# Will this change to a Trainium2 kernel pass its check?

The kernel runs 3 model parts in a row (sana, mpt1b, qwenmoe) on the 8 cores of one Trainium2 chip. It is written with Tile and Bass and kept as a source tree under src/, which a build step joins into one file. The check builds it, runs it in the instruction-level simulator with the race detector on, and compares the outputs with a reference. The source before the change passes.

## The change

~~~diff
--- a/src/sana/order.py
+++ b/src/sana/order.py
@@ -68,16 +68,14 @@
     project.turn_query(k, 2)
     mix.attend(k, 2)
     project.turn_query(k, 3)
-    up.prepare(k)
     mix.turn(k, 2)
     mix.attend(k, 3)
-    up.finish(k)
     mix.turn(k, 3)
     ln_mid.put_means(k)
     next_mid.share_means(k)
 def mlp(k):
     acts.use(k, acts.GELU)
-    pe.warm(k, 26, 5)
+    pe.warm(k, 26, 3)
     out.step(k, 0)
     out.step(k, 1)
     ln_mid.turn(k, 0)
@@ -88,8 +86,10 @@
     out.step(k, 3)
     ln_mid.turn(k, 2)
     out.share(k, 2)
+    up.prepare(k)
     ln_mid.turn(k, 3)
     out.share(k, 3)
+    up.finish(k)
     ln_mid.root(k, 0)
     up.step(k, 0)
     ln_mid.root(k, 1)
~~~

## Review

The change moves up.prepare and up.finish from the attention part into mlp and lowers one argument of pe.warm from 5 to 3. This look asks in which order mlp runs its steps.

~~~text
$ cat -n src/sana/order.py | sed -n '78,138p'
78	def mlp(k):
79	    acts.use(k, acts.GELU)
80	    pe.warm(k, 26, 5)
81	    out.step(k, 0)
82	    out.step(k, 1)
83	    ln_mid.turn(k, 0)
84	    out.share(k, 0)
85	    out.step(k, 2)
86	    ln_mid.turn(k, 1)
87	    out.share(k, 1)
88	    out.step(k, 3)
89	    ln_mid.turn(k, 2)
90	    out.share(k, 2)
91	    ln_mid.turn(k, 3)
92	    out.share(k, 3)
93	    ln_mid.root(k, 0)
94	    up.step(k, 0)
95	    ln_mid.root(k, 1)
96	    up.step(k, 1)
97	    up.turn(k, 0)
98	    ln_mid.root(k, 2)
99	    up.turn(k, 1)
100	    up.step(k, 2)
101	    ln_mid.root(k, 3)
102	    up.turn(k, 2)
103	    pe.warm(k, 8, 5)
104	    up.step(k, 3)
105	    up.turn(k, 3)
106	    alibi.make(k)
107	    acts.use(k, acts.LOG_EXP)
108	    pe.warm(k, 24, 5)
109	    down.step(k, 0)
110	    pe.warm(k, 10, 5)
111	    for t in range(1, 4):
112	        down.step(k, t)
~~~

The change names up.prepare and up.finish as parts of the up module, whose source is not yet printed. This look asks what these two functions read, write and wait for in src/sana/up.py.

~~~text
$ cat -n src/sana/up.py | sed -n '1,80p'
1	from src.common.arena import SIDE
2	from src.common.exchange import wait
3	from src.common.kit import ACT, ALU, P
4	from src.common.outbox import post, turn_out
5	from src.common.pe import chain
6	from src.common.stream import filled
7	from src.sana.config import B_M, B_UP, BIAS, BLOCKS, BROW_PARTS, CHUNKS, COLS, F_UP, UP
8	from src.sana.dense import product
9	from src.sana.plan import COL_PARTS, COL_RESTS
10	def clear(k):
11	    k.nc.vector.memset(k.buf["hidR"][:], 0.0)
12	def prepare(k):
13	    nc, b, w = k.nc, k.buf, k.buf["sana.wup"]
14	    nc.vector.tensor_copy(b["bcol"][:], b["cols"][:, B_M : B_M + CHUNKS]).then_inc(k.sem("bcol"), 1)
15	    nc.tensor.wait_ge(k.sem("bcol"), 1)
16	    nc.tensor.wait_ge(filled(k, "sana.wup"), 16 * COL_PARTS)
17	    nc.tensor.wait_ge(k.sem("rest.sana.wup"), 16 * COL_RESTS)
18	    nc.tensor.wait_ge(k.free[SIDE], BIAS)
19	    bank = k.bank[SIDE][:, 0:COLS]
20	    for j in range(CHUNKS):
21	        g = j % 4
22	        row = b["bcol"][:, j : j + 1].to_broadcast([P, 32])
23	        last = nc.tensor.matmul(bank[32 * g : 32 * g + 32, :], row, w[:, j, :], start=j < 4, stop=j + 4 >= CHUNKS)
24	    last.then_inc(k.full[SIDE], 1)
25	    high, low = b["bpart"][:, 0, :], b["bpart"][:, 1, :]
26	    nc.scalar.wait_ge(k.full[SIDE], BIAS + 1)
27	    nc.scalar.activation(high, bank, ACT.Identity, scale=1 / 32).then_inc(k.sem("up_p"), 1)
28	    nc.vector.wait_ge(k.sem("up_p"), 1)
29	    nc.vector.scalar_tensor_tensor(low, bank, 1 / 32, high, ALU.mult, ALU.subtract).then_inc(k.free[SIDE], 1)
30	def finish(k):
31	    nc, b = k.nc, k.buf
32	    nc.tensor.wait_ge(k.sem("brow"), 16 * BROW_PARTS)
33	    nc.tensor.wait_ge(k.free[SIDE], BIAS + 1)
34	    pairs = [(b["ones"][:, :], b["bpart"][:, j, :]) for j in range(2)]
35	    pairs.append((b["ones"][0:1, :], b["brow"][0:1, B_UP : B_UP + COLS]))
36	    chain(nc, k.bank[SIDE][:, 0:COLS], pairs).then_inc(k.full[SIDE], 1)
37	    nc.scalar.wait_ge(k.full[SIDE], BIAS + 2)
38	    nc.scalar.copy(b["bvec"][:], k.bank[SIDE][:, 0:COLS]).then_inc(k.free[SIDE], 1)
39	def step(k, t):
40	    nc, b, n = k.nc, k.buf, UP + t
41	    wait(k, nc.tensor, "h2", t)
42	    acc = product(k, n, t, "h2T", "sana.wup", COL_PARTS)
43	    ut = b["ut"][:, t % 2, :]
44	    nc.vector.wait_ge(k.sem("mid_p"), t + 1)
45	    if t >= 2:
46	        nc.vector.wait_ge(k.sem("up_h"), t - 1)
47	    nc.vector.wait_ge(k.full[n % 4], n // 4 + 1)
48	    nc.vector.scalar_tensor_tensor(ut, acc, b["midr"][:, t : t + 1], b["bvec"][:], ALU.mult, ALU.add).then_inc(k.free[n % 4], 1)
49	    if t >= 2:
50	        m = F_UP[t - 2]
51	        nc.scalar.wait_ge(k.full[4 + m % 3], m // 3 + 1)
52	    nc.scalar.wait_ge(k.free[n % 4], n // 4 + 1)
53	    nc.scalar.activation(b["hs"][:, t % 2, 0:COLS], ut, ACT.Gelu_apprx_tanh).then_inc(k.sem("up_h"), 1)
54	def turn(k, t):
55	    nc, b = k.nc, k.buf
56	    m = F_UP[t]
57	    nc.tensor.wait_ge(k.sem("up_h"), t + 1)
58	    bank = turn_out(k, m, b["hs"][:, t % 2, :], BLOCKS)
59	    nc.vector.wait_ge(k.full[4 + m % 3], m // 3 + 1)
60	    nc.vector.tensor_copy(b["hidO"][:, t, :], bank[:, 0:256])
61	    nc.vector.tensor_copy(b["hidR"][0:24, t, :], bank[0:24, 256:384]).then_inc(k.free[4 + m % 3], 1)
62	    k.pool.wait_ge(k.free[4 + m % 3], m // 3 + 1)
63	    post(k, b["hidT"], b["hidO"], b["hidR"], "hid", t)
~~~

up.prepare waits free[SIDE] at BIAS and full[SIDE] at BIAS + 1 while up.finish waits full[SIDE] at BIAS + 2. The module src/sana/config.py is where up.py imports BIAS, UP and F_UP from. This look asks which counts those names stand for.

~~~text
$ cat -n src/sana/config.py | sed -n '1,80p'
1	TILES = 4
2	DIM = 2240
3	CHUNKS = 18
4	HEADS, HEAD_COLS = 9, 288
5	REPEATED = 64
6	COLS = 280
7	GROUPS = ((0, 128), (1, 128), (2, 32))
8	BLOCKS = (128, 128, 24)
9	ROWS = (1, 2, 3, 0)
10	KV, QUERY, MIX, OUT, UP, DOWN, ACC_END = 0, 8, 12, 16, 20, 24, 28
11	LN_IN, F_QUERY, F_MIX, F_MID, F_UP, FLIP_END = 0, (12, 14, 16, 17), (13, 15, 18, 19), (20, 21, 22, 23), (24, 25, 26, 27), 28
12	STATE, BIAS, SIDE_END = 2, 3, 5
13	G_A, B_A, G_M, B_M = 0, 18, 36, 39
14	B_UP, B_DOWN, BROW = 0, 280, 560
15	BROW_PARTS = 2
16	ONES = 64
~~~

The change also lowers the third argument of pe.warm from 5 to 3 at line 80 of src/sana/order.py. This look asks what pe.warm does with that argument in src/common/pe.py.

~~~text
$ cat -n src/common/pe.py | sed -n '1,60p'
1	from src.common.arena import SIDE
2	def chain(nc, out, pairs, first=True, close=True):
3	    for i, (lhsT, rhs) in enumerate(pairs):
4	        last = nc.tensor.matmul(out, lhsT, rhs, start=first and i == 0, stop=close and i == len(pairs) - 1)
5	    return last
6	def flip_by_products(nc, bank, blocks, ident):
7	    for j, block in enumerate(blocks):
8	        rows, w = block.shape[0], block.shape[1]
9	        last = nc.tensor.matmul(bank[0:w, 128 * j : 128 * j + rows], block, ident[0:rows, 0:rows], start=True, stop=True)
10	    return last
11	def flip(nc, bank, blocks, ident, pitch=128):
12	    for j, block in enumerate(blocks):
13	        rows, w = block.shape[0], block.shape[1]
14	        last = nc.tensor.transpose(bank[0:w, j * pitch : j * pitch + rows], block, ident[0:rows, 0:rows])
15	    return last
16	def warm(k, n, uses):
17	    k.nc.tensor.wait_ge(k.free[SIDE], uses)
18	    for _ in range(n):
19	        k.nc.tensor.matmul(k.bank[SIDE][:, 0:128], k.buf["ident"][:], k.buf["ident"][:], start=True, stop=True)
~~~

BIAS is 3, pe.warm waits free[SIDE] for its argument, and the lines of up.py show bcol, bpart, bvec and cols among the tiles that prepare and finish touch. Open hazards: shared bytes of these tiles, bank SIDE with warm, tensor and scalar queue order, early reads of bvec. This look asks what src/sana/plan.py places beside them.

~~~text
$ cat -n src/sana/plan.py | sed -n '1,80p'
1	import concourse.bass as bass
2	from src.common.kit import BF, F32, P
3	from src.common.stream import wide
4	from src.sana.config import BROW, CHUNKS, COLS, DIM, HEAD_COLS, ONES, REPEATED, TILES
5	CORE = ("core_a", "core_b", "hbm")
6	SHARDS = {
7	    "sana_w_o": (None, CORE), "sana_b_o": (CORE,), "sana_g_m": (CORE,),
8	    "sana_w_mup": (None, CORE), "sana_b_mup": (CORE,), "sana_w_mdown": (None, CORE), "sana_b_mdown": (CORE,),
9	}
10	BUFFERS = {
11	    "x": ("c", 0, (P, TILES, DIM), BF),
12	    "h": ("a", 0, (P, TILES, CHUNKS, P), BF),
13	    "mixT": ("b", 0, (P, TILES, CHUNKS, P), BF),
14	    "h2T": ("a", 0, (P, TILES, CHUNKS, P), BF),
15	    "hidT": ("b", 0, (P, TILES, CHUNKS, P), BF),
16	    **{f"y0_{t}": ("c", 4480 * t, (P, 8, COLS), BF) for t in range(TILES - 1)},
17	    "brow": ("keep", 1408, (1, BROW), BF),
18	    "bo": ("keep", 2560, (P, COLS), BF),
19	    "xres": ("keep", 4832, (P, TILES, COLS), BF),
20	    "x1": ("keep", 7072, (P, TILES, COLS), F32),
21	    "lnst": ("keep", 11552, (P, TILES, 5, 6), F32),
22	    "lnmv": ("keep", 12032, (P, TILES, 2), F32),
23	    "lntmp": ("keep", 12064, (P, TILES), F32),
24	    "lnr": ("keep", 12096, (P, TILES), F32),
25	    "midst": ("keep", 12128, (P, TILES, 1, 6), F32),
26	    "midgot": ("keep", 12224, (P, TILES, 8, 6), F32),
27	    "midmv": ("keep", 12992, (P, TILES, 2), F32),
28	    "midtmp": ("keep", 13024, (P, TILES), F32),
29	    "midr": ("keep", 13056, (P, TILES), F32),
30	    "midmean": ("keep", 1024, (P, TILES), F32),
31	    "mid0": ("keep", 1056, (P, TILES), F32),
32	    "bvec": ("work", 30464, (P, COLS), F32),
33	    "ut": ("work", 31584, (P, 2, COLS), F32),
34	    "midwg": ("work", 33824, (P, 8, 19), F32),
35	    "midws": ("work", 34432, (P, 19), F32),
36	    "midwm": ("work", 34528, (P, 19), F32),
37	    "midwb": ("work", 34624, (P, 19), F32),
38	    "bcol": ("work", 30208, (P, CHUNKS), BF),
39	    "bpart": ("work", 31584, (P, 2, COLS), BF),
40	    "kt": ("work", 0, (P, TILES, HEAD_COLS), BF),
41	    "vt": ("work", 2304, (P, TILES, HEAD_COLS), BF),
42	    "qs": ("work", 4608, (P, 2, HEAD_COLS), BF),
43	    "qT": ("work", 5760, (P, 3, TILES * P), BF),
44	    "saug": ("work", 8832, (P, 3, 132), BF),
45	    "den": ("work", 9632, (P, 2, 3, 4), F32),
46	    "rec": ("work", 9728, (P, 2, 3, 4), F32),
47	    "ms": ("work", 9824, (P, 2, HEAD_COLS), BF),
48	    "mixO": ("work", 10976, (P, TILES, 256), BF),
49	    "mixR": ("work", 13024, (32, TILES, P), BF),
50	    "zs": ("work", 14048, (P, 2, HEAD_COLS), BF),
51	    "h2O": ("work", 15200, (P, TILES, 256), BF),
52	    "h2R": ("work", 17248, (32, TILES, P), BF),
53	    "hs": ("work", 18272, (P, 2, HEAD_COLS), BF),
54	    "hidO": ("work", 19424, (P, TILES, 256), BF),
55	    "hidR": ("work", 21472, (32, TILES, P), BF),
56	    "ys": ("work", 22496, (P, TILES, COLS), BF),
57	}
58	def out_rows(k, t):
59	    return k.buf[f"y0_{t}"][:] if t < TILES - 1 else k.buf["x"][:, t, :].rearrange("p (r c) -> p r c", r=8)
60	def first_column(engine, core):
61	    first = core * HEAD_COLS - ((core + 1) >> 3) * REPEATED
62	    return engine.snap(first.with_bounds(min_val=0, max_val=DIM - HEAD_COLS))
63	def _heads(k, source, bias):
64	    def parts(slot):
65	        cols = bass.ds(k.head0, HEAD_COLS)
66	        rows = source[0:2176, cols].rearrange("(k p) c -> p k c", p=P)
67	        last = [(slot[0:ONES, 17, :], source[2176:DIM, cols]), (slot[ONES : ONES + 1, 17, :], bias[cols].unsqueeze(0))]
68	        return [(slot[:, 0:17, :], rows), *last]
69	    return parts
70	def clear_chunks(k):
71	    v, b = k.nc.vector, k.buf
72	    for name in ("sana.wk", "sana.wv", "sana.wq"):
73	        v.memset(b[name][ONES:P, 17, :], 0.0)
74	    v.memset(b["sana.wo"][0:REPEATED, 14, :], 0.0)
75	    for name in ("sana.wup", "sana.wdown"):
76	        v.memset(b[name][96:P, 17, :], 0.0)
77	    v.memset(b["h"][ONES:P, :, 17, :], 0.0).then_inc(k.sem("chunks"), 1)
78	    v.wait_ge(k.sem("chunks"), 1)
79	    v.memset(b["h"][ONES : ONES + 1, :, 17, :], 1.0).then_inc(k.sem("chunks"), 1)
80	def _by_core(source, rows):
~~~

In mlp, ln_mid.turn, ln_mid.root and out.share stand around the new place of up.prepare and up.finish. This look asks what src/sana/ln_mid.py does on each engine and with which waits.

~~~text
$ cat -n src/sana/ln_mid.py | sed -n '1,80p'
1	from src.common import ln_cols
2	from src.common.kit import ALU
3	from src.common.outbox import post
4	from src.common.stream import filled
5	from src.sana.config import BLOCKS, COLS, DIM, F_MID, G_M
6	from src.sana.plan import OUT_PARTS, OUT_RESTS
7	NORM = ln_cols.ColumnNorm("mid", 0, 0, 0, COLS, DIM, F_MID, BLOCKS, G_M)
8	def clear(k):
9	    k.nc.vector.memset(k.buf["h2R"][:], 0.0)
10	def share_means(k):
11	    k.nc.vector.wait_ge(filled(k, "sana.wo"), 16 * OUT_PARTS)
12	    k.nc.vector.wait_ge(k.sem("rest.sana.wo"), 16 * OUT_RESTS)
13	    k.nc.vector.wait_ge(k.sem("bo"), 16)
14	    ln_cols.share_means(k, NORM, "sana.wo", "bo")
15	def put_means(k):
16	    b = k.buf
17	    ln_cols.put_means(k, NORM, "sana.wo")
18	    bias = b["midwm"][:, 18:19]
19	    k.nc.vector.tensor_scalar(b["mid0"][:], b["lnmv"][:, :, 0], bias, None, ALU.add).then_inc(k.sem("mid_0"), 1)
20	def turn(k, t):
21	    b = k.buf
22	    ln_cols.turn(k, NORM, t, b["zs"], b["h2O"][:, t, :], b["h2R"][0 : BLOCKS[2], t, :])
23	    post(k, b["h2T"], b["h2O"], b["h2R"], "h2", t)
24	def root(k, t):
25	    ln_cols.root(k, NORM, t)
~~~

Lines 32 and 39 of src/sana/plan.py put bvec directly before ut and bpart on the first bytes of ut; src/sana/up.py line 48 reads bvec on vector with no wait for free[SIDE] at 5, which pe.warm gave tensor before. The main hazard is a bvec read without order. This look asks who increments mid_p in src/common/ln_cols.py.

~~~text
$ cat -n src/common/ln_cols.py | sed -n '1,80p'
1	from dataclasses import dataclass
2	from src.common.consts import EPS
3	from src.common.exchange import arrival, gather_rows
4	from src.common.kit import ACT, ALU, AX
5	from src.common.norm import inverse_root_on_pool, stats
6	from src.common.outbox import turn_out
7	@dataclass(frozen=True)
8	class ColumnNorm:
9	    tag: str
10	    tiles: int
11	    sums: int
12	    means: int
13	    cols: int
14	    width: int
15	    flips: tuple
16	    blocks: tuple
17	    gain: int
18	def share_means(k, s, weight, rows=None):
19	    nc, b, sem = k.nc, k.buf, k.sem("mid_w")
20	    sums, chunks = b[s.tag + "ws"], b[weight].shape[1]
21	    nc.vector.tensor_reduce(sums[:, 0:chunks], b[weight][:, :, 0 : s.cols], AX.X, ALU.add).then_inc(sem, 1)
22	    if rows is not None:
23	        nc.vector.tensor_reduce(sums[:, chunks : chunks + 1], b[rows][:], AX.X, ALU.add).then_inc(sem, 1)
24	    k.pool.wait_ge(sem, s.sums + (1 if rows is None else 2))
25	    gather_rows(k, b[s.tag + "wg"][:], sums[:], arrival(k, s.tag + "w", 0))
26	def put_means(k, s, weight):
27	    nc, b, sem = k.nc, k.buf, k.sem("mid_m")
28	    mean, back, w = b[s.tag + "wm"], b[s.tag + "wb"], b[weight]
29	    chunks = w.shape[1]
30	    high, low = w[:, :, s.cols], w[:, :, s.cols + 1]
31	    nc.vector.wait_ge(arrival(k, s.tag + "w", 0), 16)
32	    nc.vector.tensor_reduce(back[:], b[s.tag + "wg"][:].rearrange("p r c -> p c r"), AX.X, ALU.add).then_inc(sem, 1)
33	    nc.vector.wait_ge(sem, s.means + 1)
34	    nc.vector.tensor_scalar(mean[:], back[:], 1.0 / s.width, None, ALU.mult).then_inc(sem, 1)
35	    nc.vector.wait_ge(sem, s.means + 2)
36	    nc.vector.tensor_copy(high, mean[:, 0:chunks]).then_inc(sem, 1)
37	    nc.vector.wait_ge(sem, s.means + 3)
38	    nc.vector.tensor_copy(back[:, 0:chunks], high).then_inc(sem, 1)
39	    nc.vector.wait_ge(sem, s.means + 4)
40	    nc.vector.tensor_tensor(low, mean[:, 0:chunks], back[:, 0:chunks], op=ALU.subtract).then_inc(sem, 1)
41	def center(k, s, i, n, acc, before, first, x1, z):
42	    nc, b = k.nc, k.buf
43	    mean = b[s.tag + "mean"][:, i : i + 1]
44	    nc.vector.wait_ge(k.full[n % 4], n // 4 + 1)
45	    nc.vector.tensor_reduce(mean, acc[:, s.cols : s.cols + 2], AX.X, ALU.add).then_inc(k.sem("mid_c"), 1)
46	    nc.vector.tensor_tensor(x1, acc[:, 0 : s.cols], before, op=ALU.add).then_inc(k.free[n % 4], 1)
47	    if i >= 2:
48	        m = s.flips[i - 2]
49	        nc.vector.wait_ge(k.full[4 + m % 3], m // 3 + 1)
50	    nc.vector.wait_ge(k.sem("mid_c"), s.tiles + i + 1)
51	    nc.vector.wait_ge(k.free[n % 4], n // 4 + 1)
52	    nc.vector.tensor_scalar(z[:, i % 2, 0 : s.cols], x1, mean, first, ALU.subtract, ALU.subtract).then_inc(k.sem("mid_z"), 1)
53	def share(k, s, i, x1):
54	    nc, b, sem = k.nc, k.buf, k.sem("mid_s")
55	    stats(nc, b[s.tag + "st"][:, i], x1, s.cols).then_inc(sem, 1)
56	    k.pool.wait_ge(sem, s.tiles + i + 1)
57	    gather_rows(k, b[s.tag + "got"][:, i], b[s.tag + "st"][:, i, 0, :], arrival(k, s.tag, i))
58	def turn(k, s, i, z, main, rest=None):
59	    nc, m = k.nc, s.flips[i]
60	    nc.tensor.wait_ge(k.sem("mid_z"), s.tiles + i + 1)
61	    bank = turn_out(k, m, z[:, i % 2, :], s.blocks)
62	    nc.scalar.wait_ge(k.full[4 + m % 3], m // 3 + 1)
63	    for g, w in enumerate(s.blocks):
64	        out = main[:, 128 * g : 128 * g + 128] if g < 2 else rest
65	        gain = k.buf["cols"][0:w, s.gain + g : s.gain + g + 1]
66	        last = nc.scalar.activation(out, bank[0:w, 128 * g : 128 * g + 128], ACT.Identity, scale=gain)
67	    last.then_inc(k.free[4 + m % 3], 1)
68	    k.pool.wait_ge(k.free[4 + m % 3], m // 3 + 1)
69	def root(k, s, i):
70	    nc, b, v = k.nc, k.buf, k.sem("mid_v")
71	    mv, square = b[s.tag + "mv"], b[s.tag + "tmp"][:, i : i + 1]
72	    nc.vector.wait_ge(arrival(k, s.tag, i), 16)
73	    nc.vector.bn_aggr(mv[:, i, :], b[s.tag + "got"][:, i].rearrange("p r s -> p (r s)")).then_inc(v, 1)
74	    nc.vector.wait_ge(v, 2 * (s.tiles + i) + 1)
75	    nc.vector.tensor_scalar(square, mv[:, i, 1:2], EPS[0], None, ALU.add).then_inc(v, 1)
76	    k.pool.wait_ge(v, 2 * (s.tiles + i) + 2)
77	    inverse_root_on_pool(k, b[s.tag + "r"][:, i : i + 1], square).then_inc(k.sem("mid_p"), 1)
~~~

The product call at src/sana/up.py line 42 gives the count that vector then awaits. This look asks which waits src/sana/dense.py has.

~~~text
$ cat -n src/sana/dense.py | sed -n '1,40p'
1	from src.common.kit import P
2	from src.common.pe import chain
3	from src.common.stream import filled
4	from src.sana.config import BROW_PARTS, CHUNKS, COLS
5	from src.sana.plan import COL_RESTS, OUT_RESTS
6	def product(k, n, t, source, weight, parts, bias=None, repeated=False):
7	    nc, b = k.nc, k.buf
8	    x, w = b[source], b[weight]
9	    nc.tensor.wait_ge(filled(k, weight), 16 * parts)
10	    nc.tensor.wait_ge(k.sem("rest." + weight), 16 * (OUT_RESTS if repeated else COL_RESTS))
11	    nc.tensor.wait_ge(k.free[n % 4], n // 4)
12	    pairs = [(x[:, t, c, :], w[:, c, :]) for c in range(CHUNKS)]
13	    if bias is not None:
14	        nc.tensor.wait_ge(k.sem("brow"), 16 * BROW_PARTS)
15	        pairs.append((b["ones"][0:1, :], b["brow"][0:1, bias : bias + COLS]))
16	    acc = k.bank[n % 4][:, 0 : w.shape[2]]
17	    chain(nc, acc, pairs).then_inc(k.full[n % 4], 1)
18	    return acc
19	def load_rows(k):
20	    row, at = k.buf["brow"], 0
21	    for name in ("sana_b_mup", "sana_b_mdown"):
22	        k.nc.gpsimd.dma_start(out=row[0:1, at : at + COLS], in_=k.ins[name][:].unsqueeze(0)).then_inc(k.sem("brow"), 16)
23	        at += COLS
24	    source = k.ins["sana_b_o"][:].unsqueeze(0).to_broadcast([P, COLS])
25	    k.nc.gpsimd.dma_start(out=k.buf["bo"][:], in_=source).then_inc(k.sem("bo"), 16)
~~~

src/common/ln_cols.py lines 69 to 77 show mid_p coming from pool with no scalar work, and src/sana/dense.py lines 9 to 11 do not await free[SIDE]. The hazard on bvec stays open. The names k.nc, k.pool and k.sem come from a kit object whose behaviour is not yet read. This look asks whether src/common/kit.py adds any ordering of its own between engines.

~~~text
$ cat -n src/common/kit.py | sed -n '1,80p'
1	from concourse import mybir
2	from src.common.section import Named
3	BF = mybir.dt.bfloat16
4	F32 = mybir.dt.float32
5	ALU = mybir.AluOpType
6	ACT = mybir.ActivationFunctionType
7	AX = mybir.AxisListType
8	P = 128
9	CORES = 8
10	class Kit:
11	    def __init__(self, tc, ins, outs):
12	        self.tc, self.nc = tc, tc.nc
13	        self.ins, self.outs = ins, outs
14	        self.buf = Named()
15	        self.table = {}
16	        self.sems = {}
17	        self.sent = 0
18	    @property
19	    def bank(self):
20	        return _Banks(self.buf)
21	    def sem(self, name):
22	        if name not in self.sems:
23	            self.sems[name] = self.tc.alloc_semaphore(name)
24	        return self.sems[name]
25	class _Banks:
26	    def __init__(self, buf):
27	        self.buf = buf
28	    def __getitem__(self, b):
29	        return self.buf[f"bank{b}"]
~~~

src/common/kit.py shows no ordering of its own, but its buffers come from Named in src/common/section.py. The bvec hazard remains open. This look asks whether src/common/section.py lets Tile order accesses inside a layer.

~~~text
$ cat -n src/common/section.py | sed -n '1,80p'
1	from contextlib import contextmanager
2	class Named(dict):
3	    used = ()
4	    def __getitem__(self, name):
5	        if self.used is not None and name not in self.used:
6	            self.used = (*self.used, name)
7	        return super().__getitem__(name)
8	@contextmanager
9	def section(k, name):
10	    k.end, k.finished = k.sem("done." + name), []
11	    k.buf.used = ()
12	    done = {}
13	    with k.tc.tile_critical(name=name, done=done):
14	        yield
15	        finish(k, [n for n in k.buf.used if not any(n in names for names in k.finished)])
16	        k.pool.emit()
17	        for count, names in enumerate(k.finished, 1):
18	            done[(k.end, count)] = [k.buf[n][:] for n in names]
19	def finish(k, names):
20	    k.finished.append(list(names))
21	    k.pool.nop().then_inc(k.end, 1)
~~~

src/common/section.py line 13 opens a tile_critical, and the bvec read at src/sana/up.py line 48 turns on what that means for order. This look asks whether docs/ states that accesses inside tile_critical need own semaphores.

~~~text
$ grep -rnE 'tile_critical|[Rr]ace detect|data race|happens-before' docs
(library or docs, not printed)
~~~

docs/trainium-docs/programming-models/02-tile.md, line 118, says that in the body of such a section Tile does not make one instruction wait for another. mid_p comes from ln_cols.py line 77. This look asks which engine runs inverse_root_on_pool and what it waits for in src/common/norm.py.

~~~text
$ cat -n src/common/norm.py | sed -n '1,40p'
1	from src.common.kit import ACT, ALU
2	def stats(nc, out, rows, width):
3	    for c in range(rows.shape[1] // width):
4	        last = nc.vector.bn_stats(out[:, c, :], rows[:, c * width : (c + 1) * width])
5	    return last
6	def inverse_root(nc, out, scratch, var, eps, sem, count):
7	    nc.scalar.activation(scratch, var, ACT.Ln, bias=eps).then_inc(sem, 1)
8	    nc.scalar.wait_ge(sem, count + 1)
9	    nc.scalar.activation(out, scratch, ACT.Exp, scale=-0.5).then_inc(sem, 1)
10	def inverse_root_on_pool(k, out, square):
11	    half = k.buf["eps"][0 : square.shape[0], 2:3]
12	    return k.pool.tensor_tensor(out, square, half, op=ALU.pow)
~~~

src/common/norm.py lines 10 to 12 run the root on the pool queue without a wait of their own, and no pool wait up to the root of tile 0 follows the scalar copy into bvec, so mid_p at tile 0 carries no scalar completion of bvec. The detector's exact SBUF rule was not read. What does the check report for the read of bvec at src/sana/up.py line 48?

## Verdict

1. The change moves up.prepare and up.finish into mlp and lowers the first warm there from free[SIDE] at 5 to 3.
2. Before: scalar copies bank SIDE into bvec and increments free[SIDE] to 5 (up.py 38). pe.warm(k, 26, 5) made tensor wait for 5 (pe.py 17) ahead of the product whose full count vector awaits (up.py 47), so bvec was ordered.
3. Now: that warm waits for 3, before finish. Between finish and up.step(k, 0) stands ln_mid.root(k, 0) alone: vector and pool work (ln_cols.py 69-77, norm.py 10-12). Tensor waits for h2 tile 0 (up.py 41), weights and free[0] (dense.py 9-11). Vector waits for mid_p and full[0]. None follows the scalar copy. The next wait for 5 is order.py 103, after up.step(k, 2). Within the body of the critical section that section.py 13 opens, Tile does not make one instruction wait for another.
4. Bank SIDE: warm and the products share tensor order; up.py 26, 28, 33 and 37 order the readers. Closed.
5. Bytes: bpart shares 31584 with ut; step 0's write follows finish's products through full[0]. Closed.
6. The heaviest risk fires: vector reads bvec unordered with the scalar write. Values likely right in time, but the detector likely reports it.

Forecast: data race.

## The check

~~~text
tile_stack_sana_mpt1b_qwenmoe.py: 46 modules, 1911 lines
E   concourse.bass_interp.WorkerRaceCondition: Worker process crashed during simulation: 2 (exit code 1), 4 (exit code 1), 5 (exit code 1), 7 (exit code 1)
E   Worker 2 raised bass_rust.RaceCondition: Single-core race (core 1)
E   READ(timed_kernel/bvec_125) without proper synchronization with prior op WRITE(timed_kernel/bvec_125) which is Activation instruction #86, but this READ is only synchronized with Activation instructions through #85.
E   Prior Instruction I-1284 : ACT TensorCopy wait:S[full7]>=5 out=[dt.float32@timed_kernel/bvec_125_set:[[280, 128], [1, 280]]] in=[dt.float32@bank7_set:[[512, 128], [1, 280]]]  update:S[free7]++1 layer=timed_kernel
E   Current Instruction I-1313 : DVE TensorScalarPtr wait:S[full0]>=6 out=[dt.float32@timed_kernel/ut_126_set:[[560, 128], [1, 280]]] in=[dt.float32@bank0_set:[[512, 128], [1, 280]], dt.float32@timed_kernel/midr_122_set:[[4, 128], [1, 1]], dt.float32@timed_kernel/bvec_125_set:[[280, 128], [1, 280]]] op0=AluOpType.mult reverse0=False op1=AluOpType.add reverse1=False apply_transpose=False is_tensor_scalar_addr=False is_scalar_tensor_tensor=True is_tensor_tensor_scan=False negate_second_output=False  update:S[free0]++1 layer=timed_kernel
E   Prior WRITE AP: PhysicalAccessPattern(ap=[[280, 128], [1, 280]], offset=0, dtype=dt.float32, dynamic_ap_info=None, memref='timed_kernel/bvec_125', memsetref='timed_kernel/bvec_125_set', shape_register=None, bass_ap=None)
E   Current READ AP: PhysicalAccessPattern(ap=[[280, 128], [1, 280]], offset=0, dtype=dt.float32, dynamic_ap_info=None, memref='timed_kernel/bvec_125', memsetref='timed_kernel/bvec_125_set', shape_register=None, bass_ap=None)
E   Shadow view of prior WRITE:883
E   Shadow view of current READ:883
E   Prior Instruction Traceback:
E     File "test_sim_stack_sana_mpt1b_qwenmoe.py", line 1161, in test_tile_stack_sana_mpt1b_qwenmoe
E       _rtest()
E     File "test_sim_stack_sana_mpt1b_qwenmoe.py", line 867, in test_tile_stack_sana_mpt1b_qwenmoe
E       _ret = tile_stack_sana_mpt1b_qwenmoe_kernel(tc, ins, outs)
E     File "src/main.py:8, in tile_stack_sana_mpt1b_qwenmoe_kernel
E       schedule__run(tc, ins, outs)
E     File "src/schedule.py:43, in schedule__run
E       sana_order__mlp(k)
E     File "src/sana/order.py:92, in sana_order__mlp
E       sana_up__finish(k)
E     File "src/sana/up.py:38, in sana_up__finish
E       nc.scalar.copy(b["bvec"][:], k.bank[common_arena__SIDE][:, 0:sana_config__COLS]).then_inc(k.free[common_arena__SIDE], 1)
E   Current Instruction Traceback:
E     File "test_sim_stack_sana_mpt1b_qwenmoe.py", line 1161, in test_tile_stack_sana_mpt1b_qwenmoe
E       _rtest()
E     File "test_sim_stack_sana_mpt1b_qwenmoe.py", line 867, in test_tile_stack_sana_mpt1b_qwenmoe
E       _ret = tile_stack_sana_mpt1b_qwenmoe_kernel(tc, ins, outs)
E     File "src/main.py:8, in tile_stack_sana_mpt1b_qwenmoe_kernel
E       schedule__run(tc, ins, outs)
E     File "src/schedule.py:43, in schedule__run
E       sana_order__mlp(k)
E     File "src/sana/order.py:94, in sana_order__mlp
E       sana_up__step(k, 0)
E     File "src/sana/up.py:48, in sana_up__step
E       nc.vector.scalar_tensor_tensor(ut, acc, b["midr"][:, t : t + 1], b["bvec"][:], common_kit__ALU.mult, common_kit__ALU.add).then_inc(k.free[n % 4], 1)
E   caused by RuntimeError: in instruction I-1313: OpDebugInfo(OpDebugInfoData { op_name: None, tensorizer_id: None, filename: Some("tile_stack_sana_mpt1b_qwenmoe.py"), lineno: Some(1629), bass_funcname: Some("sana_up__step"), kernel_name: Some("test_tile_stack_sana_mpt1b_qwenmoe:timed_kernel"), 
E   (The other workers' errors are in this exception's `raised`, and on stderr.)
1 failed
~~~

## Finding the cause

Core 1 reports a race on bvec, with the vector read I-1313 ordered only through Activation instruction 85 while I-1284, the write, is number 86. Does a vector wait for free[7] at BIAS + 2 before the first read of bvec clear the check?

The message names the scalar write of bvec (src/sana/up.py line 38, I-1284, increments free7) and the vector read (line 48, I-1313, waits full0 at 6). The read follows scalar instructions through 85 and the write is 86. Before, pe.warm(k, 26, 5) at src/sana/order.py line 80 held tensor until free7 reached 5, so the product behind full0 carried the order. The change lowered that count to 3 and left no wait for 5 between up.finish and up.step(k, 0). The fifth increment of free7 is the scalar copy itself: consts gives two, state one, up.prepare one. A vector wait for BIAS + 2 at tile 0 restores the order, and later tiles follow on the same engine.

~~~diff
--- a/src/sana/up.py
+++ b/src/sana/up.py
@@ -42,6 +42,8 @@
     acc = product(k, n, t, "h2T", "sana.wup", COL_PARTS)
     ut = b["ut"][:, t % 2, :]
     nc.vector.wait_ge(k.sem("mid_p"), t + 1)
+    if t == 0:
+        nc.vector.wait_ge(k.free[SIDE], BIAS + 2)
     if t >= 2:
         nc.vector.wait_ge(k.sem("up_h"), t - 1)
     nc.vector.wait_ge(k.full[n % 4], n // 4 + 1)
~~~

The check likely passes: vector waits for the fifth increment of free7 before the first read of bvec, tensor and scalar need nothing from vector behind that wait to give it, and the moved calls keep their new places.

~~~text
tile_stack_sana_mpt1b_qwenmoe.py: 46 modules, 1913 lines
Relative error of output 0 in the simulator: 2.824e-03
Relative error of output 1 in the simulator: 4.236e-03
Relative error of output 2 in the simulator: 5.108e-03
1 passed
~~~

## Why

In src/sana/up.py, up.finish has scalar copy bank 7 into bvec and raise free7 to 5; before the patch, up.step had vector read bvec without its own wait on free7. Before the change, the first pe.warm in mlp held tensor for free7 at 5, ahead of the product whose full0 count vector awaits. The change lowered that count to 3 and moved up.finish behind it; the runs do not separate these edits. The check reported a RaceCondition on core 1: read I-1313 was synchronized with Activation instructions only through #85, while write I-1284 is #86. With a vector wait for free7 at BIAS + 2 in tile 0's step, the check passed. In these versions, bvec's first read held when tensor, ahead of the product, or vector itself waited for free7 at 5, and raced when neither did.

Read before the verdict: src/sana/order.py:78-138, src/sana/up.py:1-80, src/sana/config.py:1-80, src/common/pe.py:1-60, src/sana/plan.py:1-80, src/sana/ln_mid.py:1-80, src/common/ln_cols.py:1-80, src/sana/dense.py:1-40, src/common/kit.py:1-80, src/common/section.py:1-80, src/common/norm.py:1-40.
